# Will this change to a Trainium2 kernel pass its check?

The kernel runs 3 model parts in a row (gemma1b, dsv2, olmo1) on the 8 cores of one Trainium2 chip. It is written with Tile and Bass and kept as a source tree under src/, which a build step joins into one file. The check builds it, runs it in the instruction-level simulator with the race detector on, and compares the outputs with a reference. The source before the change passes.

## The change

~~~diff
--- a/src/common/ffn.py
+++ b/src/common/ffn.py
@@ -33,6 +33,24 @@
         if i + ring >= len(tiles) and (not split or len(tiles) <= ring):
             s.free(dve, counts[-1], bank, *[second] * bool(wide))
     return counts
+def lift_waiting(nc, s, tiles, depth, gate, up, moving, place, columns):
+    for i in tiles:
+        bank, at = place(i)
+        for w, first in ((gate, at), (up, at + columns)):
+            for k in range(depth):
+                last = nc.tensor.matmul(bank[: w(i, k).shape[-1], first : first + columns], w(i, k), moving(k), start=k == 0, stop=k == depth - 1)
+    return s.pe.up(last)
+def leave_waiting(nc, s, groups, columns, act_fn, act, hidden):
+    ring, counts = act.shape[1], []
+    for j, (bank, tiles, rows) in enumerate(groups):
+        n = len(tiles)
+        got = bank[:rows, : 2 * columns * n].rearrange("p (i w c) -> p i w c", i=n, w=2)
+        lit = act[:rows, j % ring, : columns * n].rearrange("p (i c) -> p i c", i=n)
+        if j >= ring:
+            nc.scalar.wait_ge(s.dve.sem, counts[j - ring])
+        nc.vector.wait_ge(s.act.sem, s.act.up(nc.scalar.activation(lit, got[:, :, 0, :], act_fn)))
+        counts.append(s.dve.up(nc.vector.tensor_tensor(hidden(tiles)[:rows], lit, got[:, :, 1, :], ALU.mult)))
+        s.free(s.dve, counts[-1], bank)
 def lower(nc, s, banks, outs, depth, down, hidden, ready, out, columns, view, halves=None, between=None, beside=None, sent=()):
     pe, sc, dve = s.pe, s.act, s.dve
     ring, freed, last_of = len(banks), [], {}
--- a/src/dsv2/keys.py
+++ b/src/dsv2/keys.py
@@ -2,15 +2,15 @@
 from src.dsv2.config import LATENT_TILES as L
 def rotary(env, m):
     nc, c, b = env.nc, env.c, env.banks
-    with env.lanes.section("dsv2.rotary", [m.latall, m.lv, m.kr, m.kt, c.turn32, c.cos2, c.sin2, b[4]]) as s:
+    with env.lanes.section("dsv2.rotary", [m.latall, m.lv, m.kr, m.kt, c.turn32, c.cos2, c.sin2, b[1]]) as s:
         pe, dve, pool = s.pe, s.dve, s.pool
         raw = m.latall[:, :, L, :]
-        swapped = pe.up(nc.tensor.matmul(b[4][:, :256], c.turn32[:, :], raw, start=True, stop=True))
+        swapped = pe.up(nc.tensor.matmul(b[1][:, :256], c.turn32[:, :], raw, start=True, stop=True))
         wide, order = (lambda ap: ap.rearrange("p (c j) -> p c j", c=8)), (lambda ap: ap.rearrange("p (j c) -> p c j", c=8))
         with_cos = pool.up(nc.gpsimd.tensor_tensor(wide(m.kt[:, 0, :]), raw, order(c.cos2[:]), ALU.mult))
         s.free(pool, pool.up(nc.gpsimd.tensor_copy(m.lv[:].rearrange("p k (c j) -> p c k j", c=8), m.latall[:, :, :L, :])), m.lv)
         nc.vector.wait_ge(pe.sem, swapped)
-        t = dve.up(nc.vector.tensor_tensor(wide(m.kt[:, 1, :]), wide(b[4][:, :256]), order(c.sin2[:]), ALU.mult))
+        t = dve.up(nc.vector.tensor_tensor(wide(m.kt[:, 1, :]), wide(b[1][:, :256]), order(c.sin2[:]), ALU.mult))
         nc.vector.wait_ge(dve.sem, t)
         nc.vector.wait_ge(pool.sem, with_cos)
         for h in range(2):
@@ -19,7 +19,7 @@
 def prepare(env, m):
     env.nc.gpsimd.memset(m.kr[:], 0.0)
 def run(env, m):
-    nc, b = env.nc, [env.banks[i] for i in (5, 6, 7, 4)]
+    nc, b = env.nc, [env.banks[i] for i in (2, 4, 5, 6)]
     with env.lanes.section("dsv2.keys", [m.latall, m.lv, m.lift, m.kn, m.v, *b]) as s:
         pe, act = s.pe, s.act
         for h in range(2):
--- a/src/dsv2/layer.py
+++ b/src/dsv2/layer.py
@@ -7,38 +7,37 @@
     loads = {name: (w, rows(env, name)) for w, name in ((m.wkv, "w_kv"), (m.wq, "w_q"), (m.lift, "w_lift"))}
     loads["w_o"] = pieces(m.wo, rows(env, "w_o"), (1,))
     return loads
-def _fold(nc, s, m, c, w, k, freed, parts):
+def _fold(nc, s, m, c, w, k, terms, parts):
     g = lambda k: gain(c, "dsv2_g_a")[:, k : k + 1]
     if k + G < TILES:
-        term = m.wtmp[:, k % 2, : w.shape[2]]
-        if k - 2 in freed:
-            nc.scalar.wait_ge(s.dve.sem, freed[k - 2])
+        term = m.wtmp[:, len(terms) % 2, : w.shape[2]]
+        if len(terms) > 1:
+            nc.scalar.wait_ge(s.dve.sem, terms[-2])
         nc.vector.wait_ge(s.act.sem, s.act.up(nc.scalar.activation(term, w[:, k + G, :], ACT.Copy, scale=g(k + G))))
     for to, columns in parts:
         if k + G < TILES:
             ins = nc.vector.scalar_tensor_tensor(to, columns(w[:, k, :]), g(k), columns(term), ALU.mult, ALU.add)
         else:
             ins = nc.vector.tensor_scalar(to, columns(w[:, k, :]), g(k), None, ALU.mult)
-        freed[k] = s.dve.up(ins)
-def fold_kv(env, m):
-    freed = {}
-    def work(s, tiles):
+        count = s.dve.up(ins)
+    if k + G < TILES:
+        terms.append(count)
+def folds(env, m):
+    terms = []
+    heads = lambda ap: ap.rearrange("p (h e) -> p h e", h=2)
+    def keys(s, tiles):
         for k in tiles:
             rotary = m.wkr[:, k, :].rearrange("p (r e) -> p r e", r=2), lambda ap: ap[:, 512:576].unsqueeze(1).to_broadcast([128, 2, 64])
-            _fold(env.nc, s, m, env.c, m.wkv, k, freed, [(m.wkv[:, k, :512], lambda ap: ap[:, :512]), rotary])
-    return (m.wkv, m.wkr, m.wtmp, env.c.gain), work
-def fold_q(env, m):
-    freed = {}
-    heads = lambda ap: ap.rearrange("p (h e) -> p h e", h=2)
-    def work(s, tiles):
+            _fold(env.nc, s, m, env.c, m.wkv, k, terms, [(m.wkv[:, k, :512], lambda ap: ap[:, :512]), rotary])
+    def queries(s, tiles):
         for k in tiles:
             rotary = heads(m.wqr[:, k, :]), lambda ap: heads(ap)[:, :, 128:192]
-            _fold(env.nc, s, m, env.c, m.wq, k, freed, [(heads(m.wq[:, k, :])[:, :, :128], lambda ap: heads(ap)[:, :, :128]), rotary])
-    return (m.wq, m.wqr, m.wtmp, env.c.gain), work
+            _fold(env.nc, s, m, env.c, m.wq, k, terms, [(heads(m.wq[:, k, :])[:, :, :128], lambda ap: heads(ap)[:, :, :128]), rotary])
+    return (m.wkv, m.wkr, m.wq, m.wqr, m.wtmp, env.c.gain), keys, queries
 def fold_rest(env, m, tiles):
-    tensors, work = fold_q(env, m)
-    with env.lanes.section("dsv2.fold_q", tensors) as s:
-        work(s, tiles)
+    _, _, queries = folds(env, m)
+    with env.lanes.section("dsv2.fold_q", [m.wq, m.wqr, m.wtmp, env.c.gain]) as s:
+        queries(s, tiles)
 def lift_loads(env, m):
     out = []
     for name, tensors in (("w_gate", (m.gate0, m.gate1)), ("w_up", (m.up0, m.up1))):
--- a/src/dsv2/queries.py
+++ b/src/dsv2/queries.py
@@ -2,13 +2,14 @@
 from src.common.consts import ACT, ALU
 from src.dsv2.config import GEMMA_TILES as G, SCALE, TILES
 ORDER = (2, 0, 1)
+BANK = {2: 3, 0: 5, 1: 6}
 def products(env, m):
     nc, b = env.nc, env.banks
-    with env.lanes.section("dsv2.queries", [m.yall, m.wq, m.wqr, *b[:3]]) as s:
+    with env.lanes.section("dsv2.queries", [m.yall, m.wq, m.wqr, *(b[i] for i in BANK.values())]) as s:
         for n in ORDER:
             for k in range(G):
                 w = m.wqr[:, k, :] if n == 2 else m.wq[:, k, 192 * n : 192 * n + 128]
-                last = nc.tensor.matmul(b[n][:, :256], w, m.yall[:, :, k, :], start=k == 0, stop=k == G - 1)
+                last = nc.tensor.matmul(b[BANK[n]][:, :256], w, m.yall[:, :, k, :], start=k == 0, stop=k == G - 1)
             s.pe.up(last)
 def squares(env, m):
     with env.lanes.section("dsv2.squares", [m.yall, m.sqall]) as s:
@@ -22,20 +23,20 @@
     return s.pe.up(last)
 def turn(env, m):
     nc, c, b = env.nc, env.c, env.banks
-    uses = [m.q, m.t, m.sqall, m.rsq, c.turn32, c.cos2, c.sin2, c.weights2, c.eps, *b[:4], b[7]]
+    uses = [m.q, m.t, m.sqall, m.rsq, c.turn32, c.cos2, c.sin2, c.weights2, c.eps, b[0], *(b[i] for i in BANK.values()), b[7]]
     with env.lanes.section("dsv2.turn", uses) as s:
         pe, act, dve, pool = s.pe, s.act, s.dve, s.pool
         wide, order = (lambda ap: ap.rearrange("p (c j) -> p c j", c=8)), (lambda ap: ap.rearrange("p (j c) -> p c j", c=8))
-        got = act.up(nc.scalar.activation(m.q[:, 2, :], b[2][:, :256], ACT.Copy, scale=SCALE))
+        got = act.up(nc.scalar.activation(m.q[:, 2, :], b[BANK[2]][:, :256], ACT.Copy, scale=SCALE))
         sums = _roots(env, s, m, b[7])
         nc.tensor.wait_ge(act.sem, got)
-        swapped = pe.up(nc.tensor.matmul(b[3][:, :256], c.turn32[:, :], m.q[:, 2, :], start=True, stop=True))
+        swapped = pe.up(nc.tensor.matmul(b[0][:, :256], c.turn32[:, :], m.q[:, 2, :], start=True, stop=True))
         nc.gpsimd.wait_ge(act.sem, got)
         with_cos = pool.up(nc.gpsimd.tensor_tensor(wide(m.t[:, 0, :]), wide(m.q[:, 2, :]), order(c.cos2[:]), ALU.mult))
         nc.vector.wait_ge(pe.sem, swapped)
-        t = dve.up(nc.vector.tensor_tensor(wide(m.t[:, 1, :]), wide(b[3][:, :256]), order(c.sin2[:]), ALU.mult))
+        t = dve.up(nc.vector.tensor_tensor(wide(m.t[:, 1, :]), wide(b[0][:, :256]), order(c.sin2[:]), ALU.mult))
         for n in (0, 1):
-            act.up(nc.scalar.activation(m.q[:, n, :], b[n][:, :256], ACT.Copy, scale=SCALE))
+            act.up(nc.scalar.activation(m.q[:, n, :], b[BANK[n]][:, :256], ACT.Copy, scale=SCALE))
         root = norms.root(nc, s, m.rsq[:], b[7][:, 0:2], c.eps[:, 4:5], (pe, sums), scale=1.0 / 2048)
         nc.vector.wait_ge(dve.sem, t)
         nc.vector.wait_ge(pool.sem, with_cos)
--- a/src/gemma1b/ffn.py
+++ b/src/gemma1b/ffn.py
@@ -4,12 +4,14 @@
 TILES_ROWS = [(i, rows) for i, (_, rows) in enumerate(HIDDEN_TILES)]
 AT = [at for at, _ in HIDDEN_TILES]
 ROWS = [rows for _, rows in HIDDEN_TILES]
+MORE = 8 * (OWN - FIRST)
+WAIT = {0: (0, 1), 1: (2, 3), 2: (4, 5), 4: (6,)}
+def _weights(m):
+    gate = lambda i, k: m.gate[:, k, AT[i] : AT[i] + ROWS[i]]
+    return gate, lambda i, k: m.up0[:, k, AT[i] : AT[i] + ROWS[i]] if k < LATE else m.up1[:, k - LATE, AT[i] : AT[i] + ROWS[i]]
 def _lift(nc, s, m, banks, tiles, hid, moving, columns, between=None):
     return ffn.lift(
-        nc, s, banks, tiles, TILES,
-        lambda i, k: m.gate[:, k, AT[i] : AT[i] + ROWS[i]],
-        lambda i, k: m.up0[:, k, AT[i] : AT[i] + ROWS[i]] if k < LATE else m.up1[:, k - LATE, AT[i] : AT[i] + ROWS[i]],
-        moving,
+        nc, s, banks, tiles, TILES, *_weights(m), moving,
         ACT.Gelu_apprx_tanh, lambda i: m.act[:, i, :], lambda i: hid[: ROWS[i], i, :], columns, between=between,
     )
 def _lower(nc, s, m, banks, outs, hid, out, ready, columns, halves=None, between=None):
@@ -28,12 +30,17 @@
         ready = _lift(nc, s, m, b[0:3], TILES_ROWS, m.hida, lambda k: m.hall[:, :, k, :], 8 * FIRST, between=lambda i: early(s, i))
         out = ffn.in_halves(SPLIT, m.parta0, m.parta1)
         _lower(nc, s, m, b[3:7], range(TILES), m.hida, out, ready, 8 * FIRST, (SPLIT, m.parta0, m.parta1), lambda i: late(s, i))
-def lift_piece(env, m, first, last, banks=(0, 1, 2)):
-    nc, lanes, b = env.nc, env.lanes, [env.banks[i] for i in banks]
-    with lanes.section("gemma.lift", [m.hallc, m.gate, m.up0, m.up1, m.act, m.hidb, *b[: min(3, last - first)]]) as s:
-        _lift(nc, s, m, b[0:3], TILES_ROWS[first:last], m.hidb, lambda k: m.hallc[:, :, k, :], 8 * (OWN - FIRST))
+def lift_waiting(env, m, *tiles):
+    place = {i: (env.banks[b], 2 * MORE * j) for b, group in WAIT.items() for j, i in enumerate(group)}
+    banks = {id(place[i][0]): place[i][0] for i in tiles}.values()
+    with env.lanes.section("gemma.lift", [m.hallc, m.gate, m.up0, m.up1, *banks]) as s:
+        ffn.lift_waiting(env.nc, s, tiles, TILES, *_weights(m), lambda k: m.hallc[:, :, k, :], place.get, MORE)
+def leave_waiting(env, m):
+    groups = [(env.banks[b], tiles, ROWS[tiles[-1]]) for b, tiles in WAIT.items()]
+    with env.lanes.section("gemma.leave", [m.act, m.hidb, *(bank for bank, _, _ in groups)]) as s:
+        ffn.leave_waiting(env.nc, s, groups, MORE, ACT.Gelu_apprx_tanh, m.act, lambda tiles: m.hidb[:, tiles[0] : tiles[-1] + 1, :])
 def lower_piece(env, m, first, last):
     nc, lanes, b = env.nc, env.lanes, env.banks
     with lanes.section("gemma.lower", [m.hidb, (m.down0, m.down1)[first // SPLIT], (m.down0, m.down1)[(last - 1) // SPLIT], m.partb, *b[3 : 3 + min(3, last - first)]]) as s:
-        _lower(nc, s, m, b[3:6], range(first, last), m.hidb, lambda n: m.partb[:, :, n, :], (), 8 * (OWN - FIRST))
+        _lower(nc, s, m, b[3:6], range(first, last), m.hidb, lambda n: m.partb[:, :, n, :], (), MORE)
 
--- a/src/gemma1b/fold.py
+++ b/src/gemma1b/fold.py
@@ -1,28 +1,25 @@
 from src.common import ffn, norms
 from src.common.consts import ALU, gain
 from src.gemma1b.config import FIRST, OWN, SPLIT, TILES
-def run(env, m, second, out):
-    start(env, m, second)
-    finish(env, m, second, out)
+PARTS = ((0, SPLIT), (SPLIT, TILES))
 def _view(m, second):
     a, z = (FIRST, OWN) if second else (0, FIRST)
     return z - a, m.fsq[:, :, : z - a], m.fold[:, :, : z - a]
-def start(env, m, second):
-    nc, c, bank = env.nc, env.c, env.banks[7]
+def start(env, m, part=None):
+    nc, c, second = env.nc, env.c, part is None
     t, sq, yg = _view(m, second)
-    parts = [(0, TILES, m.sumsb)] if second else [(0, SPLIT, m.sumsa0), (SPLIT, TILES, m.sumsa1)]
-    with env.lanes.section("gemma.fold", [*(sums for _, _, sums in parts), m.fold, m.fsq, c.ident, c.gain, bank]) as s:
+    (a, z), sums, bank = ((0, TILES), m.sumsb, env.banks[7]) if second else (PARTS[part], (m.sumsa0, m.sumsa1)[part], env.banks[7 - part])
+    with env.lanes.section("gemma.fold", [sums, m.fold, m.fsq, c.ident, c.gain, bank]) as s:
         s.warm()
-        for first, last, sums in parts:
-            full = ffn.fold(nc, s.pe, c.ident, bank[:, first * t : last * t], lambda r: sums[:, r, :, :])
-        y = bank[:, : TILES * t].rearrange("p (n t) -> p n t", n=TILES)
+        full = ffn.fold(nc, s.pe, c.ident, bank[:, : (z - a) * t], lambda r: sums[:, r, :, :])
+        y = bank[:, : (z - a) * t].rearrange("p (n t) -> p n t", n=z - a)
         nc.scalar.wait_ge(s.pe.sem, full)
-        got = s.act.up(norms.squares(nc, sq, y))
+        got = s.act.up(norms.squares(nc, sq[:, a:z, :], y))
         s.free(s.act, got, m.fsq)
         nc.vector.wait_ge(s.act.sem, got)
-        s.dve.up(nc.vector.tensor_tensor(yg, y, norms.over_tokens(gain(c, "gemma1b_g_m2"), t), ALU.mult))
+        s.dve.up(nc.vector.tensor_tensor(yg[:, a:z, :], y, norms.over_tokens(gain(c, "gemma1b_g_m2")[:, a:z], t), ALU.mult))
 def finish(env, m, second, out):
-    nc, c, bank = env.nc, env.c, env.banks[6]
+    nc, c, bank = env.nc, env.c, env.banks[6 if second else 5]
     t, sq, yg = _view(m, second)
     x1 = m.x1b if second else m.x1
     with env.lanes.section("gemma.folded", [m.fold, m.fsq, m.rs2, x1, out, c.ones, c.eps, bank]) as s:
--- a/src/schedule.py
+++ b/src/schedule.py
@@ -94,11 +94,16 @@
     stream.run(([more["w_kv"]], down0, down1, [more["w_q"]], [more["w_lift"]], more["w_o"]))
     d_ffn.prepare(env, d.gate0, d.gate1, d.up0)
     d_keys.prepare(env, d)
-    tensors, keys = d_layer.fold_kv(env, d)
-    more, queries = d_layer.fold_q(env, d)
-    early = lambda s, i: keys(s, range(2 * i - 10, 2 * i - 8)) if i > 4 else None
-    late = lambda s, i: keys(s, [i + 4]) if i < 5 else queries(s, range(FOLDED)) if i == 8 else None
-    g_ffn.first(env, g, (*tensors, *more), early, late)
+    tensors, keys, queries = d_layer.folds(env, d)
+    early = lambda s, i: keys(s, range(2 * i - 8, 2 * i - 6)) if i > 3 else None
+    def late(s, i):
+        if i < 3:
+            keys(s, [i + 6])
+        elif i == 3:
+            env.nc.scalar.preload_act_table_set(LOG_EXP)
+        else:
+            queries(s, [i - 4])
+    g_ffn.first(env, g, tensors, early, late)
 def dsv2_attention(env, d, g, o):
     nc, tc, stream = env.nc, env.tc, env.stream
     lifts = d_layer.lift_loads(env, d)
@@ -108,18 +113,22 @@
         stream.sent(env.lanes)
         stream.gate()
         stream.batch(lifts[0])
-        g_ffn.lift_piece(env, g, 0, 4)
-        nc.scalar.preload_act_table_set(LOG_EXP)
-        g_fold.run(env, g, False, d.y0a)
+        g_ffn.lift_waiting(env, g, 0)
+        g_fold.start(env, g, 0)
+        g_ffn.lift_waiting(env, g, 1)
+        g_fold.start(env, g, 1)
+        g_fold.finish(env, g, False, d.y0a)
+        g_ffn.lift_waiting(env, g, 2)
         r.gather(2, d.y0a[:])
         d_latent.run(env, d)
         r.gather(3, d.lat[:])
         stream.sent(env.lanes)
         stream.gate()
         stream.run([load] for load in lifts[1:3])
+        g_ffn.lift_waiting(env, g, 3, 4, 5, 6)
         d_layer.fold_rest(env, d, range(FOLDED, GEMMA_TILES))
         nc.scalar.preload_act_table_set(GELU)
-        g_ffn.lift_piece(env, g, 4, 7, banks=(3, 4, 6))
+        g_ffn.leave_waiting(env, g)
         d_ffn.prepare(env, d.up1)
         d_ffn.prepare_lower(env, d)
         stream.batch(lifts[3])
@@ -157,7 +166,7 @@
     more = o_layer.loads(env, o)
     stream.run((more["k"][:2], more["k"][2:]))
     env.nc.scalar.preload_act_table_set(LOG_EXP)
-    g_fold.start(env, g, True)
+    g_fold.start(env, g)
     d_ffn.pack_more(env, d)
     g_fold.finish(env, g, True, env.c.y0t)
     env.nc.scalar.preload_act_table_set(SILU)
~~~

## Review

The diff moves banks, splits the gemma fold and replaces lift_piece by lift_waiting and leave_waiting. In what order do the sections of gemma_ffn and dsv2_attention stand in src/schedule.py, and which loads stand between them?

~~~text
$ cat -n src/schedule.py | sed -n '80,158p'
80	        stream.sent(env.lanes)
81	        stream.gate()
82	        stream.batch(lifts[2])
83	        g_attn_out.run(env, g)
84	        r.gather(3, g.h2[:])
85	        stream.sent(env.lanes, [g.pause])
86	        r.gather(4, g.h2c[:])
87	        ffn.warm(env, env.banks[7], g.gate, 5)
88	        setup.fill_rest(nc, env.lanes, env.arena, env.c, t)
89	def gemma_ffn(env, g, d):
90	    stream = env.stream
91	    stream.gate()
92	    down0, down1 = g_layer.lower_loads(env, g)
93	    more = d_layer.attention_loads(env, d)
94	    stream.run(([more["w_kv"]], down0, down1, [more["w_q"]], [more["w_lift"]], more["w_o"]))
95	    d_ffn.prepare(env, d.gate0, d.gate1, d.up0)
96	    d_keys.prepare(env, d)
97	    tensors, keys = d_layer.fold_kv(env, d)
98	    more, queries = d_layer.fold_q(env, d)
99	    early = lambda s, i: keys(s, range(2 * i - 10, 2 * i - 8)) if i > 4 else None
100	    late = lambda s, i: keys(s, [i + 4]) if i < 5 else queries(s, range(FOLDED)) if i == 8 else None
101	    g_ffn.first(env, g, (*tensors, *more), early, late)
102	def dsv2_attention(env, d, g, o):
103	    nc, tc, stream = env.nc, env.tc, env.stream
104	    lifts = d_layer.lift_loads(env, d)
105	    with Round(tc, [g.sumsa0[:], g.sumsa1[:], d.yall[:], d.latall[:]]) as r:
106	        r.scatter(0, g.parta0[:])
107	        r.scatter(1, g.parta1[:])
108	        stream.sent(env.lanes)
109	        stream.gate()
110	        stream.batch(lifts[0])
111	        g_ffn.lift_piece(env, g, 0, 4)
112	        nc.scalar.preload_act_table_set(LOG_EXP)
113	        g_fold.run(env, g, False, d.y0a)
114	        r.gather(2, d.y0a[:])
115	        d_latent.run(env, d)
116	        r.gather(3, d.lat[:])
117	        stream.sent(env.lanes)
118	        stream.gate()
119	        stream.run([load] for load in lifts[1:3])
120	        d_layer.fold_rest(env, d, range(FOLDED, GEMMA_TILES))
121	        nc.scalar.preload_act_table_set(GELU)
122	        g_ffn.lift_piece(env, g, 4, 7, banks=(3, 4, 6))
123	        d_ffn.prepare(env, d.up1)
124	        d_ffn.prepare_lower(env, d)
125	        stream.batch(lifts[3])
126	        nc.scalar.preload_act_table_set(LOG_EXP)
127	        d_queries.squares(env, d)
128	        d_queries.products(env, d)
129	        d_queries.turn(env, d)
130	        d_keys.rotary(env, d)
131	        d_keys.run(env, d)
132	    env.nc.gpsimd.tensor_copy(env.c.y0t[:, :, :OWN], d.y0a[:])
133	    d_scores.run(env, d)
134	def dsv2_out(env, d, g, o):
135	    stream = env.stream
136	    with Round(env.tc, [d.sumsx[:], d.sums0[:], d.sums1[:], d.hall2a[:], d.hall2b[:], g.sumsb[:]]) as r:
137	        d_mix.start(env, d)
138	        r.scatter(0, d.partx[:])
139	        d_mix.products(env, d, 0)
140	        r.scatter(1, d.part0[:])
141	        d_mix.products(env, d, 1)
142	        r.scatter(2, d.part1[:])
143	        g_ffn.lower_piece(env, g, 0, 4)
144	        d_attn_out.run(env, d, False)
145	        r.gather(3, d.h2a[:])
146	        g_ffn.lower_piece(env, g, 4, 9)
147	        r.scatter(5, g.partb[:])
148	        d_attn_out.run(env, d, True)
149	        r.gather(4, d.h2b[:])
150	        stream.sent(env.lanes, [g.pause])
151	        env.nc.scalar.preload_act_table_set(SILU)
152	        d_ffn.lift(env, d)
153	def dsv2_ffn(env, d, g, o):
154	    stream = env.stream
155	    stream.gate()
156	    stream.run(d_layer.lower_loads(env, d))
157	    more = o_layer.loads(env, o)
158	    stream.run((more["k"][:2], more["k"][2:]))
~~~

The schedule lines show the order g_fold, latent, fold_rest, squares, products, turn, rotary and keys. What do the shared ffn helpers in src/common/ffn.py wait on, and which counts do they release with s.free?

~~~text
$ cat -n src/common/ffn.py | sed -n '1,80p'
1	from src.common.consts import ALU
2	def lift(nc, s, banks, tiles, depth, gate, up, moving, act_fn, act, hidden, columns, split=0, between=None):
3	    pe, sc, dve = s.pe, s.act, s.dve
4	    ring, counts, fulls = 3 if split else len(banks), [], {}
5	    def products(bank, at, w, m, ks):
6	        for k in ks:
7	            last = nc.tensor.matmul(bank[: w(m, k).shape[-1], at : at + columns], w(m, k), moving(k), start=k == 0, stop=k == depth - 1)
8	        return last
9	    if split:
10	        for ks in (range(split), range(split, depth)):
11	            for i, (m, _) in enumerate(tiles[:ring]):
12	                products(banks[2 * i], 0, gate, m, ks)
13	                last = products(banks[2 * i + 1], 0, up, m, ks)
14	                if ks[-1] == depth - 1:
15	                    fulls[i] = pe.up(last)
16	    for i, (m, rows) in enumerate(tiles):
17	        wide = split and i < ring
18	        bank, second = (banks[2 * i], banks[2 * i + 1]) if wide else (banks[i % ring],) * 2
19	        at = 0 if wide else 256
20	        if not wide:
21	            if i >= ring:
22	                nc.tensor.wait_ge(dve.sem, counts[i - ring])
23	            products(bank, 0, gate, m, range(depth))
24	            fulls[i] = pe.up(products(bank, 256, up, m, range(depth)))
25	        if between:
26	            between(i)
27	        nc.scalar.wait_ge(pe.sem, fulls[i])
28	        if i >= ring:
29	            nc.scalar.wait_ge(dve.sem, counts[i - ring])
30	        lit = sc.up(nc.scalar.activation(act(i % ring)[:rows, :columns], bank[:rows, :columns], act_fn))
31	        nc.vector.wait_ge(sc.sem, lit)
32	        counts.append(dve.up(nc.vector.tensor_tensor(hidden(m), act(i % ring)[:rows, :columns], second[:rows, at : at + columns], ALU.mult)))
33	        if i + ring >= len(tiles) and (not split or len(tiles) <= ring):
34	            s.free(dve, counts[-1], bank, *[second] * bool(wide))
35	    return counts
36	def lower(nc, s, banks, outs, depth, down, hidden, ready, out, columns, view, halves=None, between=None, beside=None, sent=()):
37	    pe, sc, dve = s.pe, s.act, s.dve
38	    ring, freed, last_of = len(banks), [], {}
39	    def product(i, n, k):
40	        last = nc.tensor.matmul(banks[i % ring][:, :columns], down(n, k), hidden(k), start=k == 0, stop=k == depth - 1)
41	        full = pe.up(last) if k == depth - 1 else None
42	        if beside:
43	            next(beside, None)
44	        return full
45	    early = outs[: ring - 1] if ready else ()
46	    for i, n in enumerate(early):
47	        for k in range(depth - 1):
48	            if i == 0:
49	                nc.tensor.wait_ge(dve.sem, ready[min(max(k, 2), depth - 2)])
50	            product(i, n, k)
51	    for i, n in enumerate(outs):
52	        if i >= ring:
53	            line, count = freed[i - ring]
54	            nc.tensor.wait_ge(line.sem, count)
55	        if i == 0 and ready:
56	            nc.tensor.wait_ge(dve.sem, ready[depth - 1])
57	        for k in range(depth - 1 if i < len(early) else 0, depth):
58	            full = product(i, n, k)
59	        bank = banks[i % ring]
60	        if i % 2:
61	            nc.vector.wait_ge(pe.sem, full)
62	            freed.append((dve, dve.up(nc.vector.tensor_copy(out(n), view(bank[:, :columns])))))
63	        else:
64	            nc.scalar.wait_ge(pe.sem, full)
65	            freed.append((sc, sc.up(nc.scalar.copy(out(n), view(bank[:, :columns])))))
66	        last_of[freed[-1][0]] = freed[-1][1]
67	        if halves and n in (halves[0] - 1, outs[-1]):
68	            for line, count in last_of.items():
69	                s.free(line, count, halves[1] if n < halves[0] else halves[2])
70	        elif sent and n == outs[-1]:
71	            for line, count in last_of.items():
72	                s.free(line, count, sent)
73	        if between:
74	            between(i)
75	    for _ in beside or ():
76	        pass
77	    if halves or sent:
78	        for line in last_of:
79	            s.tick(line)
80	def warm(env, bank, weights, count):
~~~

The helpers were shown: lift waits on its own ring counts and frees the banks of its last tiles at lines 33-34, except when split is set and there are more tiles than the ring; hooks run once per tile. What values do the constants of the gemma layer have, which set the columns of each bank?

~~~text
$ grep -rnE . src/gemma1b/config.py
1:TOKENS, WIDTH, TILES = 384, 1152, 9
2:HEADS, HEAD = 4, 256
3:OWN = 48
4:SPLIT = 5
5:FIRST = 32
6:EARLY = 4
7:LATE = 4
8:HIDDEN = 864
9:HIDDEN_TILES = [(m * 128, min(128, HIDDEN - m * 128)) for m in range(7)]
10:TURN = 24
11:QUERIES = 8 * TURN
12:ROWS = QUERIES // 2
~~~

Where does src/gemma1b/plan.py place act, hidb, fold, fsq, sumsa0 and sumsa1, and what other tensors share those bytes?

~~~text
$ cat -n src/gemma1b/plan.py | sed -n '1,80p'
1	from src.common.arena import BF16, CONST, F32, WEIGHT as W, WORK as A
2	TABLE = {
3	    "wk0": (W, [128, 4, 256], BF16),
4	    "wk1": (W + 2048, [128, 5, 256], BF16),
5	    "wv": (W + 4608, [128, 9, 256], BF16),
6	    "wq": (W + 9216, [128, 9, 256], BF16),
7	    "wo": (W + 13824, [128, 2, 1152], BF16),
8	    "gate": (W + 22080, [128, 9, 864], BF16),
9	    "up0": (W + 37632, [128, 4, 864], BF16),
10	    "up1": (W + 44544, [128, 5, 864], BF16),
11	    "down0": (W + 53184, [128, 7, 640], BF16),
12	    "down1": (W + 62144, [128, 7, 512], BF16),
13	    "xo": (A, [128, 1152], BF16),
14	    "xt": (A + 2304, [128, 9, 48], F32),
15	    "sq": (A + 4032, [128, 9, 48], BF16),
16	    "xg": (A + 4896, [128, 9, 48], F32),
17	    "rs": (A + 49600, [128, 48], F32),
18	    "kprod": (A + 6624, [128, 4, 48], F32),
19	    "ksq": (A + 7392, [128, 2, 48], BF16),
20	    "krs": (A + 7584, [128, 48], F32),
21	    "kvo": (A + 7776, [128, 4, 48], BF16),
22	    "kvall": (A + 8160, [128, 8, 4, 48], BF16),
23	    "xgo": (A + 11232, [128, 9, 48], BF16),
24	    "xq": (W + 69312, [128, 2, 1152], BF16),
25	    "sqq": (W + 73920, [128, 9, 192], BF16),
26	    "xgq": (A + 20544, [128, 9, 192], BF16),
27	    "vt": (A + 47008, [128, 2, 384], BF16),
28	    "v": (A + 43168, [128, 3, 256], BF16),
29	    "qprod": (A + 15168, [128, 4, 192], F32),
30	    "qsq": (A + 18240, [128, 2, 192], BF16),
31	    "rq": (A + 19008, [128, 2], F32),
32	    "rs2": (A + 19072, [128, 48], F32),
33	    "pause": (W + 79744, [128, 1024], BF16),
34	    "qt": (A + 19776, [128, 2, 192], BF16),
35	    "sm": (A + 20544, [128, 2, 384], F32),
36	    "p": (A + 23616, [128, 2, 384], BF16),
37	    "qraw": (A + 25920, [128, 2, 192], F32),
38	    "kraw": (A + 27456, [128, 2, 48], F32),
39	    "pt": (A + 28224, [128, 3, 192], BF16),
40	    "st": (A + 29376, [128, 16], F32),
41	    "mix": (A + 29440, [128, 2, 192], BF16),
42	    "yhead0": (A + 15168, [128, 8, 5, 24], BF16),
43	    "yhead1": (A + 17088, [128, 8, 4, 24], BF16),
44	    "ysums0": (A + 49792, [128, 8, 5, 24], BF16),
45	    "ysums1": (A + 51712, [128, 8, 4, 24], BF16),
46	    "t": (A + 30208, [128, 9, 48], F32),
47	    "h2": (A + 31936, [128, 9, 32], BF16),
48	    "h2c": (A + 32512, [128, 9, 16], BF16),
49	    "x1": (A + 45280, [128, 9, 32], F32),
50	    "x1b": (CONST + 1920, [128, 9, 16], F32),
51	    "hall": (A + 32800, [128, 8, 9, 32], BF16),
52	    "hallc": (A + 37408, [128, 8, 9, 16], BF16),
53	    "act": (A, [128, 3, 256], F32),
54	    "hida": (A + 3072, [128, 7, 256], BF16),
55	    "hidb": (A + 52096, [128, 7, 128], BF16),
56	    "parta0": (A + 6912, [128, 8, 5, 32], BF16),
57	    "parta1": (A + 9472, [128, 8, 4, 32], BF16),
58	    "partb": (A, [128, 8, 9, 16], BF16),
59	    "sumsa0": (A + 20544, [128, 8, 5, 32], BF16),
60	    "sumsa1": (A + 23104, [128, 8, 4, 32], BF16),
61	    "sumsb": (A + 49792, [128, 8, 9, 16], BF16),
62	    "fold": (A + 11520, [128, 9, 32], F32),
63	    "fsq": (A + 12672, [128, 9, 32], BF16),
64	    "nat": (A + 20736, [128, 1152], BF16),
65	}
~~~

Where does src/dsv2/plan.py place wkv, wkr, wq, wqr, wtmp, gate0, gate1, up0 and up1, which the earlier folds and loads touch?

~~~text
$ cat -n src/dsv2/plan.py | sed -n '1,80p'
1	from src.common.arena import BF16, CONST, F32, WEIGHT as W, WORK as A
2	TABLE = {
3	    "wkv": (W + 69312, [128, 16, 576], BF16),
4	    "wq": (W + 87744, [128, 16, 384], BF16),
5	    "wqr": (W + 100032, [128, 9, 128], BF16),
6	    "lift": (W + 104128, [128, 4, 512], BF16),
7	    "wo": (W + 108224, [128, 2, 2048], BF16),
8	    "gate0": (W + 116480, [128, 5568], BF16),
9	    "gate1": (W + 127616, [128, 5568], BF16),
10	    "up0": (W, [128, 5568], BF16),
11	    "up1": (W + 11136, [128, 5568], BF16),
12	    "down0": (W + 22272, [128, 6, 1024], BF16),
13	    "down1": (W + 34560, [128, 6, 1024], BF16),
14	    "wkr": (A + 25152, [128, 9, 128], BF16),
15	    "wtmp": (A + 39712, [128, 2, 576], F32),
16	    "y0a": (CONST + 5536, [128, 9, 32], BF16),
17	    "yall": (W + 138752, [128, 8, 9, 32], BF16),
18	    "sqall": (W + 143360, [128, 9, 256], BF16),
19	    "rsq": (A + 53952, [128, 2], F32),
20	    "xga": (A + 13280, [128, 16, 6], F32),
21	    "xgb": (A + 13664, [128, 16, 26], F32),
22	    "sq": (A + 15328, [128, 9, 32], BF16),
23	    "sqa": (A + 15328, [128, 16, 6], BF16),
24	    "sqb": (A + 15520, [128, 16, 26], BF16),
25	    "lv": (A + 13280, [128, 4, 256], BF16),
26	    "rs": (A + 17376, [128, 32], F32),
27	    "lat": (A + 17504, [128, 5, 32], BF16),
28	    "latg": (A + 17824, [128, 4, 32], F32),
29	    "lsq": (A + 18336, [128, 4, 32], BF16),
30	    "lrs": (A + 18592, [128, 32], F32),
31	    "mixa": (A + 18720, [128, 2, 48], BF16),
32	    "mixb": (A + 18912, [128, 2, 208], BF16),
33	    "latall": (A + 29920, [128, 8, 5, 32], BF16),
34	    "q": (A + 32480, [128, 3, 256], BF16),
35	    "kn": (A + 34016, [128, 2, 256], BF16),
36	    "kr": (A + 16352, [128, 2, 256], BF16),
37	    "v": (A + 36064, [128, 2, 256], BF16),
38	    "t": (A + 47008, [128, 2, 256], F32),
39	    "kt": (A + 20736, [128, 2, 256], F32),
40	    "sm": (W + 146944, [128, 4, 256], F32),
41	    "st": (A + 53888, [128, 16], F32),
42	    "p": (W + 138752, [128, 4, 256], BF16),
43	    "pt": (W + 144896, [128, 2, 2, 256], BF16),
44	    "partx": (A + 37088, [128, 8, 16, 6], BF16),
45	    "part0": (A + 38624, [128, 8, 8, 26], BF16),
46	    "part1": (A + 41952, [128, 8, 8, 26], BF16),
47	    "sumsx": (A + 22848, [128, 8, 16, 6], BF16),
48	    "sums0": (A + 24384, [128, 8, 8, 26], BF16),
49	    "sums1": (A + 27712, [128, 8, 8, 26], BF16),
50	    "x1": (A + 32480, [128, 16, 32], F32),
51	    "h2a": (A + 16352, [128, 16, 6], BF16),
52	    "h2b": (A + 16544, [128, 16, 26], BF16),
53	    "hall2a": (A + 3328, [128, 8, 16, 6], BF16),
54	    "hall2b": (A + 4864, [128, 8, 16, 26], BF16),
55	    "ha": (A + 17504, [128, 16, 48], BF16),
56	    "hb0": (A + 37088, [128, 8, 208], BF16),
57	    "hb1": (A + 40416, [128, 8, 208], BF16),
58	    "act": (A + 34560, [128, 3, 208], F32),
59	    "hida": (A + 19744, [128, 6, 48], BF16),
60	    "hidb": (A, [128, 6, 208], BF16),
61	    "parta": (A + 23232, [128, 8, 16, 6], BF16),
62	    "sumsa": (A + 24768, [128, 8, 16, 6], BF16),
63	    "partb0": (A + 37920, [128, 8, 8, 26], BF16),
64	    "partb1": (A + 41248, [128, 8, 8, 26], BF16),
65	    "sumsb0": (A + 44576, [128, 8, 8, 26], BF16),
66	    "sumsb1": (A + 47904, [128, 8, 8, 26], BF16),
67	    "y1t": (A + 51232, [128, 16, 32], BF16),
68	    "nat0": (A + 23232, [128, 1024], BF16),
69	    "nat1": (A + 20736, [128, 1024], BF16),
70	}
~~~

The plans gave gemma act at A to A+3072, hidb from A+52096, hallc from A+37408 to A+39712, wtmp from A+39712, and dsv2 up1 ending at W+22272 across gemma gate from W+22080. Where in src/common is it defined how a section takes its tensors, frees them and waits across sections?

~~~text
$ grep -rnE 'def (section|free|warm|up|tick|arena|lay)|class ' src/common
src/common/arena.py:5:class Arena:
src/common/arena.py:12:    def lay(self, prefix, table):
src/common/stream.py:1:class Stream:
src/common/order.py:2:class Engine:
src/common/order.py:29:class Engines:
src/common/order.py:36:class Line:
src/common/order.py:49:    def up(self, ins):
src/common/order.py:57:class Section:
src/common/order.py:68:    def free(self, line, count, *tensors):
src/common/order.py:71:    def warm(self):
src/common/order.py:73:    def tick(self, line):
src/common/order.py:100:class Lanes:
src/common/order.py:105:    def section(self, name, uses):
src/common/env.py:5:class Env:
src/common/ffn.py:80:def warm(env, bank, weights, count):
src/common/exchange.py:4:class Round:
~~~

Hazards are a bank held across sections, wtmp reuse with shared terms, split fold counts, hidden early and late timing. What do section, free, warm and tick do in src/common/order.py?

~~~text
$ cat -n src/common/order.py | sed -n '1,80p'
1	ENGINES = {"pe": "tensor", "act": "scalar", "dve": "vector", "pool": "gpsimd"}
2	class Engine:
3	    def __init__(self, engines, line, engine):
4	        self.engines, self.line, self.engine, self.waits = engines, line, engine, []
5	    def wait_ge(self, sem, count):
6	        if self.engines.section:
7	            self.waits.append((sem, count))
8	            self.engines.section.lines[self.line].learn(sem, count)
9	        else:
10	            self.engine.wait_ge(sem, count)
11	    def flush(self):
12	        for sem, count in self.waits:
13	            self.engine.wait_ge(sem, count)
14	        self.waits = []
15	    def __getattr__(self, name):
16	        op = getattr(self.engine, name)
17	        section = self.engines.section
18	        if not section or not callable(op):
19	            return op
20	        def call(*args, **kwargs):
21	            first, self.waits = self.waits[:1], self.waits[1:]
22	            self.flush()
23	            ins = op(*args, **kwargs)
24	            for sem, count in first:
25	                ins.wait_op(sem, count, "sem-ge")
26	            section.lines[self.line].touch(ins, [*args, *kwargs.values()])
27	            return ins
28	        return call if name not in ("lower_ap", "preload_act_table_set") else op
29	class Engines:
30	    def __init__(self, nc):
31	        self.nc, self.section = nc, None
32	        for line, name in ENGINES.items():
33	            setattr(self, name, Engine(self, line, getattr(nc, name)))
34	    def __getattr__(self, name):
35	        return getattr(self.nc, name)
36	class Line:
37	    def __init__(self, section, sem):
38	        self.section, self.sem, self.n = section, sem, 0
39	        self.order, self.open, self.last = {}, [], {}
40	        self.known, self.marks = {}, [{}]
41	    def learn(self, sem, count):
42	        for line in self.section.lines.values():
43	            if line.sem is sem:
44	                seen = {**(line.marks[count] if count <= line.n else {}), line: count}
45	                self.known |= {other: max(n, self.known.get(other, 0)) for other, n in seen.items()}
46	    def touch(self, ins, operands):
47	        self.order[ins.ins.name] = at = len(self.order)
48	        self.open += [(at, x.tensor.name) for x in operands if hasattr(x, "tensor")]
49	    def up(self, ins):
50	        ins.then_inc(self.sem, 1)
51	        self.n += 1
52	        at = self.order.get(ins.ins.name, -1)
53	        self.last |= {name: self.n for i, name in self.open if i <= at}
54	        self.open = [(i, name) for i, name in self.open if i > at]
55	        self.marks.append({**self.known, self: self.n})
56	        return self.n
57	class Section:
58	    def __init__(self, tc, engines, name, sems, uses):
59	        self.tc, self.engines, self.name, self.uses, self.done = tc, engines, name, list(uses), {}
60	        self.lines = {e: Line(self, sems[e]) for e in ENGINES}
61	        self.early = set()
62	    def __enter__(self):
63	        self.pe, self.act, self.dve, self.pool = self.lines.values()
64	        self.ctx = self.tc.tile_critical(name=self.name, done=self.done)
65	        self.ctx.__enter__()
66	        self.engines.section = self
67	        return self
68	    def free(self, line, count, *tensors):
69	        self.done.setdefault((line.sem, count), []).extend(t[:] for t in tensors)
70	        self.early |= {id(t) for t in tensors}
71	    def warm(self):
72	        self.pool.up(self.tc.nc.gpsimd.nop())
73	    def tick(self, line):
74	        engine = getattr(self.engines, next(ENGINES[e] for e in ENGINES if self.lines[e] is line))
75	        engine.wait_ge(line.sem, line.n)
76	        line.up(engine.nop())
77	    def _users(self, name):
78	        users = [(line, line.last[name]) for line in self.lines.values() if name in line.last]
79	        users = users or [(line, line.n) for line in self.lines.values() if line.n]
80	        for line, n in users:
~~~

order.py showed that a section passes its tensors with counts to tile_critical. Which banks and tensors does src/dsv2/latent.py take while gemma lift results would wait in banks 0 and 1?

~~~text
$ cat -n src/dsv2/latent.py | sed -n '1,70p'
1	from src.common import norms
2	from src.common.consts import ACT, ALU, gain
3	from src.dsv2.config import GEMMA_TILES as G, LATENT_TILES as L, OWN, TILES
4	SHARE = 512 * 1e-6 / 2048
5	def run(env, m):
6	    nc, lanes, c, b = env.nc, env.lanes, env.c, env.banks
7	    uses = [m.y0a, m.sq, m.rs, m.wkv, m.wkr, m.lat, m.latg, m.lsq, m.lrs, c.ones, c.gain, c.eps, b[5], b[6], b[7]]
8	    with lanes.section("dsv2.latent", uses) as s:
9	        s.warm()
10	        pe, act, dve = s.pe, s.act, s.dve
11	        squared = act.up(norms.squares(nc, m.sq[:], m.y0a[:]))
12	        for n in range(L + 1):
13	            for k in range(G):
14	                w = m.wkv[:, k, 128 * n : 128 * n + 128] if n < L else m.wkr[:, k, :]
15	                last = nc.tensor.matmul(b[5][:, OWN * n : OWN * n + OWN], w, m.y0a[:, k, :], start=k == 0, stop=k == G - 1)
16	        down = pe.up(last)
17	        nc.tensor.wait_ge(act.sem, squared)
18	        of_x = pe.up(norms.total(nc, c.ones, b[7][:, :OWN], lambda k: m.sq[:, k % G, :], TILES))
19	        y = b[5][:, : L * OWN].rearrange("p (n t) -> p n t", n=L)
20	        nc.scalar.wait_ge(pe.sem, down)
21	        sq = act.up(norms.squares(nc, m.lsq[:], y))
22	        nc.tensor.wait_ge(act.sem, sq)
23	        total = pe.up(norms.total(nc, c.ones, b[6][:, :OWN], lambda k: m.lsq[:, k, :], L))
24	        nc.vector.wait_ge(pe.sem, of_x)
25	        share = dve.up(nc.vector.tensor_scalar(m.lrs[:], b[7][:, :OWN], SHARE, None, ALU.mult))
26	        nc.vector.wait_ge(pe.sem, total)
27	        nc.vector.wait_ge(dve.sem, share)
28	        both = dve.up(nc.vector.tensor_tensor(m.lrs[:], m.lrs[:], b[6][:, :OWN], ALU.add))
29	        nc.vector.wait_ge(act.sem, sq)
30	        lg = dve.up(nc.vector.tensor_tensor(m.latg[:], y, norms.over_tokens(gain(c, "dsv2_g_c"), OWN), ALU.mult))
31	        root = norms.root(nc, s, m.lrs[:], m.lrs[:], c.eps[:, 3:4], (dve, both))
32	        first = norms.root(nc, s, m.rs[:], b[7][:, :OWN], c.eps[:, 4:5], (dve, share), scale=1.0 / 2048)
33	        nc.vector.wait_ge(act.sem, root)
34	        nc.vector.wait_ge(dve.sem, lg)
35	        dve.up(nc.vector.tensor_tensor(m.lat[:, :L, :], m.latg[:], norms.over_tiles(m.lrs[:], L), ALU.mult))
36	        nc.vector.wait_ge(act.sem, first)
37	        s.free(dve, dve.up(nc.vector.tensor_tensor(m.lat[:, L, :], b[5][:, L * OWN : L * OWN + OWN], m.rs[:], ALU.mult)), m.lat)
38	        s.tick(dve)
~~~

latent takes banks 5, 6 and 7, away from banks 0 and 1, where tiles 0 to 2 wait at that point, and from banks 2 and 4, which are filled later. Where do the docs treat tile_critical and manual scheduling?

~~~text
$ grep -rnE 'tile_critical|manual_schedule' docs
(library or docs, not printed)
~~~

The docs grep pointed to 02-tile.md line 118 on. How does a section with done= order its users, and what about a semaphore set reused by a later section while bank 0 still waits?

~~~text
$ cat -n docs/trainium-docs/programming-models/02-tile.md | sed -n '116,192p'
(library or docs, not printed)
~~~

02-tile.md line 157, on sections with done=: until the context closes a listed semaphore goes on counting across sections, the body's own wait_ge is raised by its count at entry, and an increment in the body is held back as long as the section before has not reached its full count (line 174 excepts increments from other cores). What values do FOLDED, GEMMA_TILES and TILES have in the dsv2 config, on which the new late hook depends?

~~~text
$ cat -n src/dsv2/config.py | sed -n '1,30p'
1	WIDTH, TILES, OWN = 2048, 16, 32
2	SPLIT = 8
3	FOLDED = 5
4	GEMMA_TILES = 9
5	HEADS, NOPE, ROPE = 2, 128, 64
6	LATENT_TILES = 4
7	SCALE = 0.093819419
8	HIDDEN, HIDDEN_ROWS = 684, [128] * 5 + [44]
9	FIRST = 6
~~~

FOLDED is 5, GEMMA_TILES 9 and TILES 16, and late indices 4 to 8 give query tiles 0 to 4. How are the banks laid out in src/common, where do the helpers that the split fold calls stand, and how is a table preload inside a section handled?

~~~text
$ grep -rnE 'preload_act_table_set|def (squares|over_tokens|over_tiles|total|gain|root|fold)|return|GELU|LOG_EXP|banks =' src/common
src/common/arena.py:11:        self.banks = [stack.enter_context(nc.psum_tensor(f"bank{i}", [128, 512], F32)) for i in range(8)]
src/common/arena.py:20:        return SimpleNamespace(**out)
src/common/arena.py:22:    return bank[:, :].bitcast(BF16)
src/common/stream.py:35:    return [(tensor, source[:, a:z, :], dst[:, a:z, :]) for a, z in zip(edges, edges[1:])]
src/common/tables.py:9:    return m
src/common/tables.py:14:    return np.stack(cols, axis=1).astype(np.float32)
src/common/order.py:19:            return op
src/common/order.py:27:            return ins
src/common/order.py:28:        return call if name not in ("lower_ap", "preload_act_table_set") else op
src/common/order.py:35:        return getattr(self.nc, name)
src/common/order.py:56:        return self.n
src/common/order.py:67:        return self
src/common/order.py:82:                return [(line, n)]
src/common/order.py:83:        return users
src/common/order.py:99:        return self.ctx.__exit__(*exc)
src/common/order.py:108:        return Section(self.tc, self.engines, name, sems, uses)
src/common/setup.py:27:    return t
src/common/setup.py:60:def gains(nc, dve, c, got, first, last):
src/common/consts.py:34:LOG_EXP, GELU, SILU = "natural_log_exp_and_others", "gelu_apprx_tanh_and_others", "silu_and_others"
src/common/consts.py:35:def gain(c, name):
src/common/consts.py:37:    return c.gain[:, first : first + rows]
src/common/env.py:9:        self.banks = self.arena.banks
src/common/ffn.py:8:        return last
src/common/ffn.py:35:    return counts
src/common/ffn.py:44:        return full
src/common/ffn.py:86:    return lambda n: first[:, :, n, :] if n < split else second[:, :, n - split, :]
src/common/ffn.py:87:def fold(nc, pe, ident, into, parts):
src/common/ffn.py:90:    return pe.up(last)
src/common/exchange.py:10:        return self
src/common/exchange.py:14:        return self.ctx.__exit__(*exc)
src/common/exchange.py:30:        return self.cc.last_trigger
src/common/exchange.py:45:    return to.pnc, to.rid, get_dma_mask_from_physical(int(arm) % 128, phys)
src/common/softmax.py:20:    return counts
src/common/softmax.py:25:    return s.act.up(nc.scalar.activation(out, out, ACT.Exp, scale=-1.0))
src/common/norms.py:2:def squares(nc, out, src):
src/common/norms.py:3:    return nc.scalar.activation(out, src, ACT.Square)
src/common/norms.py:4:def total(nc, ones, bank, sq, tiles):
src/common/norms.py:7:    return last
src/common/norms.py:8:def root(nc, s, out, bank, bias, ready, scale=1.0):
src/common/norms.py:13:    return s.act.up(nc.scalar.activation(out, out, ACT.Exp, scale=-0.5))
(44 lines in all)
~~~

Bytes, counts and banks read so far show no hazard that fires.

## Verdict

1. The change holds gate and up products in banks 0, 1, 2 and 4 until leave_waiting, splits the first gemma fold, shares the wtmp ring and moves dsv2 banks.
2. Banks: a pair takes 2 x 2 x 128 = 512 columns, the width in arena.py line 11. Meanwhile the fold uses 7, 6 and 5, latent 5, 6, 7 (latent.py line 7). The sections of the diff that use these banks list them; by 02-tile.md line 153, in a section with done= Tile holds an instruction of the body back behind earlier work on its tensors, and holds dependent later code back until the value listed for the tile is reached.
3. Inside leave_waiting ACT waits counts[j - 3] before reusing act, DVE waits ACT, and the bank is freed at the DVE count. Each of the three slots of act holds 256 columns, exactly one pair.
4. Shared wtmp: from the third term of a list on, ACT waits for terms[-2], the last DVE reader of its slot. Key tiles 7 and 8 take no term (k + 9 < 16).
5. Coverage: early gives key tiles 0-5, late 6-8 and query tiles 0-4; FOLDED is 5.
6. Fold: parts 0-5 and 5-9 write separate slices of fold and fsq; finish follows both through the done counts.
7. Gemma gate shares bytes with dsv2 up1 (W+22080 to W+22272); prepare and the load of up1 come after lift_waiting in the schedule. The likely ground for their order at run time is the alias rule of 02-tile.md line 154.
8. Semaphore sets: a listed semaphore goes on counting across sections until the context closes (line 157), so reuse by a later section is likely safe.
9. Open: the table preload inside the section body; the functions after it are Copy, Square, Ln and Exp. The scores section was not read. Likely harmless.

Forecast: passes.

## The check

~~~text
tile_stack_gemma1b_dsv2_olmo1.py: 48 modules, 2021 lines
Relative error of output 0 in the simulator: 5.159e-03
Relative error of output 1 in the simulator: 6.776e-03
Relative error of output 2 in the simulator: 7.658e-03
1 passed
~~~

## What the pass rests on

The check printed 1 passed, with relative errors of 5.159e-03, 6.776e-03 and 7.658e-03. The safety rests most on waiting products lying in banks that the fold and latent sections leave alone. What does the check report if tiles 0 and 1 wait in bank 7 in place of bank 0?

Bank 0 holds the gate and up products of tiles 0 and 1 from lift_waiting until leave_waiting, while g_fold.start(env, g, 0) writes bank 7 columns 0 to 160 and latent writes its columns 0 to 32. The sections list the bank, so their accesses to it are likely ordered, but nothing saves its contents. With bank 7 in WAIT, the fold should overwrite the finished gate products of tile 0 (columns 0 to 128) and 32 columns of its up products, all accesses being ordered, so leave_waiting should compute hidb from foreign sums and the outputs should differ.

~~~diff
--- a/src/gemma1b/ffn.py
+++ b/src/gemma1b/ffn.py
@@ -5,7 +5,7 @@
 AT = [at for at, _ in HIDDEN_TILES]
 ROWS = [rows for _, rows in HIDDEN_TILES]
 MORE = 8 * (OWN - FIRST)
-WAIT = {0: (0, 1), 1: (2, 3), 2: (4, 5), 4: (6,)}
+WAIT = {7: (0, 1), 1: (2, 3), 2: (4, 5), 4: (6,)}
 def _weights(m):
     gate = lambda i, k: m.gate[:, k, AT[i] : AT[i] + ROWS[i]]
     return gate, lambda i, k: m.up0[:, k, AT[i] : AT[i] + ROWS[i]] if k < LATE else m.up1[:, k - LATE, AT[i] : AT[i] + ROWS[i]]
~~~

Wrong values are likely: the build and the race detector should accept the kernel, every bank access should stay ordered, and the comparison with the reference should fail on at least one output, without a deadlock.

~~~text
tile_stack_gemma1b_dsv2_olmo1.py: 48 modules, 2021 lines
Relative error of output 0 in the simulator: 2.663e-01
Relative error of output 1 in the simulator: 6.776e-03
Relative error of output 2 in the simulator: 7.658e-03
E   AssertionError: relative error 2.663374e-01 > 2e-2 in output 0
E   assert 0.2663374431093627 < 0.02
1 failed
~~~

## Why

WAIT in src/gemma1b/ffn.py keeps the gate and up products of hidden tiles 0 and 1 in bank 0 until leave_waiting reads them. Between lift_waiting of tile 0 and that read, the first gemma fold writes banks 7, 6 and 5, and dsv2.latent writes 5, 6 and 7. This version passed. With bank 7 in place of bank 0, output 0 had a relative error of 2.663e-01 against a limit of 2e-2; the other two errors stayed the same and no race was reported. The runs do not separate the fold's writes from latent's, and they isolate neither banks 1, 2 and 4 nor the shared wtmp ring. In these runs, the outputs matched where nothing overwrote a product's columns before its reader, and output 0 failed where later sections wrote columns of a waiting product.

Read before the verdict: src/schedule.py:80-158, src/common/ffn.py:1-80, src/gemma1b/plan.py:1-80, src/dsv2/plan.py:1-80, src/common/order.py:1-80, src/dsv2/latent.py:1-70, docs/trainium-docs/programming-models/02-tile.md:116-192, src/dsv2/config.py:1-30.
